# Will this change to a Trainium2 kernel pass its check?

The kernel runs 4 model parts in a row (lintf, samvit, mingru, tinystar) on the 8 cores of one Trainium2 chip. It is written with Tile and Bass and kept as a source tree under src/, which a build step joins into one file. The check builds it, runs it in the instruction-level simulator with the race detector on, and compares the outputs with a reference. The source before the change passes.

## The change

~~~diff
--- a/src/common/section.py
+++ b/src/common/section.py
@@ -5,7 +5,7 @@
         self.engine, self.sem, self.done, self.n, self.passed = engine, sem, done, 0, {}
         self.serial = name == "pool"
     def wait(self, *marks):
-        for lane, n in filter(None, marks):
+        for lane, n in sorted(filter(None, marks), key=lambda m: m[0] is not self):
             if self.passed.get(id(lane), 0) < n:
                 self.engine.wait_ge(lane.sem, n)
                 self.passed[id(lane)] = n
--- a/src/common/vectors.py
+++ b/src/common/vectors.py
@@ -42,6 +42,6 @@
     tp = bank(k, b, [P, P], BF)
     m = mm.transposes(s.pe, [(tp, k.t[f"vec_{layer}"][:])], k.t["ident"][:])
     cols = k.t[f"cols_{layer}"]
-    s.dve.tensor_copy(cols[:], tp[:, 0 : COLUMNS[layer]], after=[m])
     s.holds(k.t[f"vec_{layer}"], cols, k.t["ident"], k.banks[b])
+    return s.dve.tensor_copy(cols[:], tp[:, 0 : COLUMNS[layer]], after=[m])
 
--- a/src/mingru/stats.py
+++ b/src/mingru/stats.py
@@ -3,10 +3,10 @@
 from src.common.kit import ACT, OP, P
 from src.mingru import plan
 from src.mingru.config import EPS, KT, WIDTH
-def fold_gain(k, s):
+def fold_gain(k, s, cols):
     w = k.w["min_w3"]
     for kt in range(KT):
-        s.dve.tensor_scalar(w[:, kt], w[:, kt], vectors.column(k, "mingru_g_a", kt), None, OP.mult)
+        s.dve.tensor_scalar(w[:, kt], w[:, kt], vectors.column(k, "mingru_g_a", kt), None, OP.mult, after=[cols])
     s.dve.tensor_scalar(k.t["min_halfb"][:], vectors.column(k, "mingru_b_f"), 1.5, 0.5, OP.add, OP.mult)
     s.holds(k.slot_of["min_w3"], k.t["min_halfb"], k.t["cols_mingru"])
 def normed(k, s, m):
--- a/src/schedule.py
+++ b/src/schedule.py
@@ -40,7 +40,6 @@
         groups[16:16] = [tin_loads.past(ins, "k"), tin_loads.past(ins, "v")]
         take = Stream(k, groups, ORDER).take
         setup.first(k, take)
-        take(2)
         setup.zeros(k)
         lintf(k, take)
         samvit(k, take)
@@ -107,16 +106,14 @@
     take(6)
     first_half_output(k)
     tables.use(k, "gelu")
+    with section(k, "min_gain") as s:
+        stats.fold_gain(k, s, vectors.columns(k, s, "mingru", 0))
+    with section(k, "tin_pair_keys") as s:
+        tin_keys.pair_keys(k, s)
     with section(k, "sam_mlp") as s:
         sam_second.mlp(k, s)
     exchange.pair_swap(k, "sums", [(k.t["sam_recv"][:], k.t["sam_send"][:])])
-    with section(k, "tin_pair_keys") as s:
-        tin_keys.pair_keys(k, s)
     tables.use(k, "ln_exp")
-    with section(k, "min_cols") as s:
-        vectors.columns(k, s, "mingru", 0)
-    with section(k, "min_gain") as s:
-        stats.fold_gain(k, s)
 def mingru(k, take):
     with section(k, "sam_finish") as s:
         stats.normed(k, s, sam_second.finish(k, s, 4))
--- a/src/setup.py
+++ b/src/setup.py
@@ -7,10 +7,10 @@
     for name in vectors.ROWS:
         k.dve.memset(k.t[f"vec_{name}"][:], 0.0)
     vectors.load(k, "first", k.act)
-    pid, x = k.sp.partition_id(), k.t["lin_x"]
-    for half in range(2):
-        k.sp.dma_start(out=x[half * 64 : half * 64 + 64, :], in_=k.ins["lintf_x"][ds(pid * 64 + half * 512, 64), :])
-    take(1, queue=k.act)
+    pid = k.sp.partition_id()
+    rows = k.ins["lintf_x"][:, :].rearrange("(h r) n -> h r n", h=2)[:, ds(pid * 64, 64), :]
+    k.sp.dma_start(out=k.t["lin_x"][:], in_=rows)
+    take(3)
     tables.use(k, "ln_exp")
     vectors.load(k, "lintf", k.act)
     with section(k, "consts") as s:
~~~

## Review

The change touches section.py wait order, vectors.columns return value, fold_gain, the order of sections in schedule.py and the lintf_x load in setup.py. What do the wait and section code in src/common/section.py do with marks and holds?

~~~text
$ cat -n src/common/section.py | sed -n '1,80p'
1	from contextlib import contextmanager
2	NAMES = ("pe", "act", "dve", "pool")
3	class Lane:
4	    def __init__(self, name, engine, sem, done):
5	        self.engine, self.sem, self.done, self.n, self.passed = engine, sem, done, 0, {}
6	        self.serial = name == "pool"
7	    def wait(self, *marks):
8	        for lane, n in filter(None, marks):
9	            if self.passed.get(id(lane), 0) < n:
10	                self.engine.wait_ge(lane.sem, n)
11	                self.passed[id(lane)] = n
12	    def count(self, inst, last=()):
13	        inst.then_inc(self.sem, 1)
14	        self.n += 1
15	        if last:
16	            self.done.setdefault((self.sem, self.n), []).extend(t[:] for t in last)
17	        return self, self.n
18	    def __getattr__(self, name):
19	        call = getattr(self.engine, name)
20	        def counted(*args, after=(), last=(), **kw):
21	            self.wait(*after, (self, self.n) if self.serial else None)
22	            return self.count(call(*args, **kw), last)
23	        return counted
24	class Section:
25	    def __init__(self, k):
26	        self.done, self.held = {}, []
27	        self.lanes = [Lane(n, getattr(k, n), k.sems[n], self.done) for n in NAMES]
28	        self.pe, self.act, self.dve, self.pool = self.lanes
29	    def holds(self, *tensors):
30	        self.held += [t[:] for t in tensors]
31	    def close(self):
32	        for lane in self.lanes:
33	            if lane.n:
34	                self.done.setdefault((lane.sem, lane.n), []).extend(self.held)
35	@contextmanager
36	def section(k, name):
37	    s = Section(k)
38	    with k.tc.tile_critical(name=name, done=s.done):
39	        yield s
40	        s.close()
~~~

Lane.wait emits one wait_ge per mark not yet passed, and only a serial lane (pool) adds its own mark; close() puts held tensors on the last count of each lane with a count. What sections and takes does src/schedule.py order around setup and in lintf?

~~~text
$ cat -n src/schedule.py | sed -n '1,80p'
1	from contextlib import ExitStack
2	from src import outputs, setup
3	from src.common import arena, consts, exchange, rows, tables, vectors
4	from src.common.kit import Kit
5	from src.common.ring import Ring
6	from src.common.section import section
7	from src.common.stream import Stream
8	from src.lintf import loads as lin_loads
9	from src.lintf import mix, norm_in, query, state
10	from src.lintf import plan as lin_plan
11	from src.lintf import second as lin_second
12	from src.mingru import gates, own, stats
13	from src.mingru import loads as min_loads
14	from src.mingru import plan as min_plan
15	from src.mingru import second as min_second
16	from src.samvit import attention as sam_attention
17	from src.samvit import bias as sam_bias
18	from src.samvit import loads as sam_loads
19	from src.samvit import plan as sam_plan
20	from src.samvit import project_in
21	from src.samvit import second as sam_second
22	from src.tinystar import attention as tin_attention
23	from src.tinystar import keys as tin_keys
24	from src.tinystar import loads as tin_loads
25	from src.tinystar import plan as tin_plan
26	from src.tinystar import queries
27	from src.tinystar import second as tin_second
28	SLOTS = 16
29	FLAT = "p a b -> p (a b)"
30	ORDER = [*range(16), 0, 6, 7, 8, 9, 10, 11, 12, 13, 1, 2]
31	PLANS = (consts.PLAN, vectors.PLAN, lin_plan.TENSORS, sam_plan.TENSORS, min_plan.TENSORS, tin_plan.TENSORS)
32	def run(tc, ins, outs):
33	    with ExitStack() as es:
34	        k = Kit(tc, ins, outs)
35	        es.enter_context(arena.placed(k, PLANS, SLOTS, min_plan.APART))
36	        k.gathers = outputs.gathers(k)
37	        es.enter_context(exchange.opened(k, k.gathers))
38	        es.enter_context(tc.manual_schedule())
39	        groups = [*lin_loads.loads(ins), *sam_loads.loads(ins), *min_loads.loads(ins), *tin_loads.loads(ins)]
40	        groups[16:16] = [tin_loads.past(ins, "k"), tin_loads.past(ins, "v")]
41	        take = Stream(k, groups, ORDER).take
42	        setup.first(k, take)
43	        take(2)
44	        setup.zeros(k)
45	        lintf(k, take)
46	        samvit(k, take)
47	        mingru(k, take)
48	        tinystar(k, take)
49	def lintf(k, take):
50	    with section(k, "lin_in") as s:
51	        state.run(k, s, norm_in.run(k, s, norm_in.stats(k, s)))
52	    exchange.all_gather(k, "state", k.t["lin_parts"][:], k.t["lin_part"][:].rearrange(FLAT), "R p c -> S p R c")
53	    take(7, sent="lin_part")
54	    with section(k, "lin_q") as s:
55	        query.run(k, s)
56	    with section(k, "sam_bias_in") as s:
57	        sam_bias.prepare(k, s)
58	    vectors.load(k, "samvit", k.pool)
59	    vectors.load(k, "mingru", k.pool)
60	    with section(k, "cols_lintf") as s:
61	        vectors.columns(k, s, "lintf", 2)
62	    k.filler = sam_bias.filler(k)
63	    with section(k, "lin_attend1") as s:
64	        x2 = lin_second.output(k, s, 1, mix.mixed(k, s, 1, mix.state(k, s)))
65	        ready = lin_second.normed(k, s, 1, *x2)
66	        tables.use(k, "gelu")
67	        ring = Ring(*lin_plan.REST[1]["ring"])
68	        sam_bias.collect(k, s, ring)
69	        lin_second.down(k, s, ring, 1, x2[0], lin_second.up(k, s, ring, ready))
70	    tables.use(k, "ln_exp")
71	    with section(k, "cols_samvit") as s:
72	        vectors.columns(k, s, "samvit", 3)
73	def first_half_mixed(k):
74	    with section(k, "lin_mixed0") as s:
75	        mix.mixed(k, s, 0)
76	def first_half_output(k):
77	    with section(k, "lin_output0") as s:
78	        lin_second.output(k, s, 0, None)
79	def first_half_norm(k):
80	    with section(k, "lin_norm0") as s:
~~~

What stands in src/schedule.py from line 80 on, around the moved min_cols, min_gain and tin_pair_keys sections?

~~~text
$ cat -n src/schedule.py | sed -n '81,160p'
81	        lin_second.normed(k, s, 0, None, None)
82	def first_half_mlp(k):
83	    with section(k, "lin_mlp0") as s:
84	        ring = Ring(*lin_plan.REST[0]["ring"])
85	        marks = lin_second.up(k, s, ring)
86	        tables.use(k, "ln_exp")
87	        m = lin_second.down(k, s, ring, 0, None, marks)
88	        rows.to_rows(k, s, k.t["lin_y0"], k.t["lin_rows0"][:], lin_plan.REST[0]["rows"], [m])
89	        s.holds(k.t["lin_rows0"])
90	def samvit(k, take):
91	    with section(k, "sam_norm") as s:
92	        project_in.normed(k, s)
93	    with section(k, "sam_kv") as s:
94	        project_in.keys_values(k, s)
95	    exchange.pair_swap(k, "kv", [(k.t["sam_k"][:, 1], k.t["sam_k"][:, 0]), (k.t["sam_v"][64:128, :], k.t["sam_v"][0:64, :])])
96	    take(4)
97	    with section(k, "sam_q") as s:
98	        project_in.queries(k, s)
99	        rows.to_rows(k, s, k.t["lin_y1"], k.t["lin_rows1"][:], lin_plan.REST[1]["rows"])
100	        s.holds(k.t["lin_rows1"], k.t["lin_y1"])
101	    outputs.send(k, "y0", 1)
102	    vectors.load(k, "tinystar", k.pool)
103	    first_half_mixed(k)
104	    with section(k, "sam_attention") as s:
105	        sam_second.attend(k, s, sam_attention.run(k, s))
106	    exchange.pair_swap(k, "hidden_in", [(k.t["sam_hh"][:, 1], k.t["sam_hh"][:, 0])])
107	    take(6)
108	    first_half_output(k)
109	    tables.use(k, "gelu")
110	    with section(k, "sam_mlp") as s:
111	        sam_second.mlp(k, s)
112	    exchange.pair_swap(k, "sums", [(k.t["sam_recv"][:], k.t["sam_send"][:])])
113	    with section(k, "tin_pair_keys") as s:
114	        tin_keys.pair_keys(k, s)
115	    tables.use(k, "ln_exp")
116	    with section(k, "min_cols") as s:
117	        vectors.columns(k, s, "mingru", 0)
118	    with section(k, "min_gain") as s:
119	        stats.fold_gain(k, s)
120	def mingru(k, take):
121	    with section(k, "sam_finish") as s:
122	        stats.normed(k, s, sam_second.finish(k, s, 4))
123	    exchange.all_gather(k, "normed", k.t["min_h"][:], k.t["min_sh"][:].rearrange(FLAT), "R p c -> S p R c")
124	    exchange.all_gather(k, "x", k.t["min_x"][:], k.t["sam_y"][:, 0:4, :].rearrange(FLAT), "R p c -> S p R c")
125	    take(1, arrived="min_h")
126	    first_half_norm(k)
127	    tables.use(k, "silu")
128	    with section(k, "sam_rows") as s:
129	        rows.to_rows(k, s, k.t["sam_y"], k.t["sam_rows"][:], sam_plan.ROWS)
130	        s.holds(k.t["sam_y"], k.t["sam_rows"], k.t["ident"])
131	    with section(k, "tin_cols") as s:
132	        vectors.columns(k, s, "tinystar", 1)
133	    with section(k, "tin_turn") as s:
134	        tin_keys.turn(k, s, range(6))
135	    with section(k, "min_gates") as s:
136	        gates.run(k, s)
137	    tables.use(k, "gelu")
138	    exchange.all_to_all(k, "z", k.t["min_z"][:], k.t["min_zs"][:].rearrange(FLAT), "R p (S c) -> S p R c")
139	    take(4, sent="min_zs")
140	    with section(k, "min_own") as s:
141	        own.run(k, s)
142	    first_half_mlp(k)
143	    outputs.send(k, "y1")
144	    outputs.send(k, "y0", 0)
145	    with section(k, "tin_pair_values") as s:
146	        tin_keys.pair_values(k, s)
147	    take(2)
148	    outputs.store(k, "y1")
149	    outputs.store(k, "y0")
150	    with section(k, "min_attend") as s:
151	        min_second.attend(k, s)
152	    with section(k, "min_mlp") as s:
153	        min_second.mlp(k, s)
154	    tables.use(k, "ln_exp")
155	def tinystar(k, take):
156	    with section(k, "tin_attention") as s:
157	        ready = queries.normed(k, s)
158	        q = queries.spread_heads(k, s, ready)
159	        mk, mv = queries.new_key_value(k, s)
160	        p = tin_attention.probabilities(k, s, tin_attention.maxima(k, s, q, mk))
~~~

Hazards named from the printed schedule: the min_w3 slot may still belong to weights that sam_mlp reads; bank 0 of the mingru columns may overlap live banks; a DVE copy to read edge now lies inside one section; the take move may reorder queues; tin_pair_keys moves ahead of sam_mlp. How does Stream issue groups and which queue does it use?

~~~text
$ cat -n src/common/stream.py | sed -n '1,60p'
1	from math import prod
2	from src.common.arena import SLOT
3	from src.common.kit import P
4	RUN = 512
5	SEMS = 4
6	PATTERNS = {1: ("p (a) -> p a",), 2: ("p (a b) -> p a b",), 3: ("p (a b c) -> p a b c",)}
7	def whole(src, *shape):
8	    return [(lambda v: v, src)], shape
9	def strips(src, *shape):
10	    n = shape[-1]
11	    return [(lambda v, c=c: v[:, :, c : min(c + RUN, n)], src[:, :, c : min(c + RUN, n)]) for c in range(0, n, RUN)], shape
12	def cols(w, lo=0, hi=None):
13	    hi = w.shape[1] if hi is None else hi
14	    return strips(w[:, lo:hi].rearrange("(k p) n -> p k n", p=P), w.shape[0] // P, hi - lo)
15	def rows(w, lo, hi):
16	    return strips(w[lo * P : hi * P, :].rearrange("(k p) n -> p k n", p=P), hi - lo, w.shape[1])
17	def side_by_side(*ws):
18	    kk, n = ws[0].shape
19	    pieces = [(lambda v, i=i: v[:, :, i, :], w[:, :].rearrange("(k p) n -> p k n", p=P)) for i, w in enumerate(ws)]
20	    return pieces, (kk // P, len(ws), n)
21	class Stream:
22	    def __init__(self, k, groups, order):
23	        self.k, self.groups, self.order, self.next = k, list(groups), order, 0
24	        self.sems = [k.tc.alloc_semaphore(f"load{i}") for i in range(SEMS)]
25	        self.gates = k.tc.alloc_semaphore("gate")
26	    def load(self, queue):
27	        k, i, group, sem = self.k, self.order[self.next], self.groups[self.next], self.sems[self.next % SEMS]
28	        slot, at, n, done = k.slots[i], 0, 0, {}
29	        with k.tc.tile_critical(name=f"load{self.next}", done=done):
30	            for name, (pieces, shape) in group:
31	                size = prod(shape)
32	                view = slot[:, at : at + size].rearrange(*PATTERNS[len(shape)], **dict(zip("abc", shape)))
33	                for select, src in pieces:
34	                    queue.dma_start(out=select(view), in_=src).then_inc(sem, 16)
35	                    n += 16
36	                k.w[name], k.slot_of[name] = view, slot
37	                at += size
38	            assert at <= SLOT, group
39	            done[(sem, n)] = [slot[:]]
40	        self.next += 1
41	    def gate(self, name, sent):
42	        k, t = self.k, self.k.t[name][:]
43	        with k.tc.tile_critical(name=f"gate_{name}", done={(self.gates, 1): [t]}):
44	            (k.sp.clobber_nop if sent else k.sp.keepalive_nop)([k.sp.lower_ap(t)])
45	            k.sp.nop().then_inc(self.gates, 1)
46	    def take(self, n, sent=None, arrived=None, queue=None):
47	        if sent or arrived:
48	            self.gate(sent or arrived, bool(sent))
49	        for _ in range(n):
50	            self.load(queue or self.k.sp)
~~~

The schedule lines show vectors.load on k.pool at lines 58, 59 and 102 and columns with banks 2, 3, 0 and 1. What do the full bodies of vectors.load and vectors.columns touch?

~~~text
$ cat -n src/common/vectors.py | sed -n '1,60p'
1	from src.common import mm
2	from src.common.arena import bank
3	from src.common.kit import BF, F32, P
4	ROWS = {
5	    "first": (("lintf_g_a", 4), ("lintf_b_a", 4), ("lintf_b_k", 4), ("lintf_b_v", 4)),
6	    "lintf": (("lintf_b_q", 4), ("lintf_b_o", 4), ("lintf_g_m", 4), ("lintf_b_m", 4), ("lintf_b_mup", 16), ("lintf_b_mdown", 4)),
7	    "samvit": (("samvit_g_a", 6), ("samvit_b_a", 6), ("samvit_b_q", 6), ("samvit_b_k", 6), ("samvit_b_v", 6), ("samvit_b_o", 6),
8	               ("samvit_g_m", 6), ("samvit_b_m", 6), ("samvit_b_up", 12), ("samvit_b_down", 6)),
9	    "mingru": (("mingru_g_a", 4), ("mingru_b_u", 1), ("mingru_b_f", 1), ("mingru_b_o", 4), ("mingru_g_m", 4)),
10	    "tinystar": (("tinystar_g_a", 6), ("tinystar_b_a", 6), ("tinystar_b_q", 6), ("tinystar_b_kk", 1), ("tinystar_b_vv", 1), ("tinystar_b_o", 6),
11	                 ("tinystar_g_m", 6), ("tinystar_b_m", 6), ("tinystar_b_up", 3), ("tinystar_b_down", 6)),
12	}
13	COLUMNS = {"first": 8, "lintf": 16, "samvit": 48, "mingru": 14, "tinystar": 40}
14	PLACE = {name: (layer, sum(n for _, n in rows[:i])) for layer, rows in ROWS.items() for i, (name, _) in enumerate(rows)}
15	def load(k, layer, queue):
16	    vec, sem, done, n = k.t[f"vec_{layer}"], k.sems["vectors_pool" if queue is k.pool else "vectors"], {}, 0
17	    with k.tc.tile_critical(name=f"vec_{layer}", done=done):
18	        for name, rows in ROWS[layer]:
19	            at = PLACE[name][1]
20	            if name[:-1] in k.ins:
21	                pieces = [(vec[at : at + 1, c * 64 : c * 64 + 64], k.ins[name[:-1]][None, :]) for c in range(2)]
22	            else:
23	                pieces = [(vec[at : at + rows, :], k.ins[name].rearrange("(c n) -> c n", n=P))]
24	            for dst, src in pieces:
25	                queue.dma_start(out=dst, in_=src).then_inc(sem, 16)
26	                n += 16
27	        done[(sem, n)] = [vec[:]]
28	def column(k, name, chunk=0):
29	    layer, at = PLACE[name]
30	    return k.t[f"cols_{layer}"][:, at + chunk : at + chunk + 1]
31	def spread(k, name, lo, hi, n):
32	    layer, at = PLACE[name]
33	    return k.t[f"cols_{layer}"][:, at + lo : at + hi].unsqueeze(2).broadcast_to([P, hi - lo, n])
34	def bias_mm(k, out, name, chunk, n):
35	    layer, at = PLACE[name]
36	    return out, k.t[f"vec_{layer}"][:], k.t["ident"][:, at + chunk : at + chunk + 1].broadcast_to([P, n])
37	def bias_row_mm(k, out, name, chunk, m):
38	    layer, at = PLACE[name]
39	    return out, k.t["ident"][:, at + chunk : at + chunk + 1].broadcast_to([P, m]), k.t[f"vec_{layer}"][:]
40	PLAN = [("const", f"vec_{layer}", [P, P], BF) for layer in ROWS] + [("const", f"cols_{layer}", [P, n], F32) for layer, n in COLUMNS.items()]
41	def columns(k, s, layer, b):
42	    tp = bank(k, b, [P, P], BF)
43	    m = mm.transposes(s.pe, [(tp, k.t[f"vec_{layer}"][:])], k.t["ident"][:])
44	    cols = k.t[f"cols_{layer}"]
45	    s.dve.tensor_copy(cols[:], tp[:, 0 : COLUMNS[layer]], after=[m])
46	    s.holds(k.t[f"vec_{layer}"], cols, k.t["ident"], k.banks[b])
~~~

The diff shows that the new min_gain section precedes sam_mlp. Where do min_w3 and slot_of occur over the whole of src?

~~~text
$ grep -rnE 'min_w3|slot_of|APART' src
src/tinystar/queries.py:24:    s.holds(h, qs, q, k.t["swap"], k.t["ident"], k.t["vec_tinystar"], k.slot_of["tin_wq"], k.banks[plan.SWAP])
src/tinystar/queries.py:34:    s.holds(kn, vn, k.slot_of["tin_wkk"])
src/tinystar/attention.py:68:    s.holds(vn, rinv, mix, tmp, p, k.t["ones"], k.t["swap"], k.slot_of["tin_k"], *(k.banks[b] for b in (plan.MIX, plan.ACROSS)))
src/tinystar/keys.py:24:    s.holds(slot, k.slot_of[name])
src/tinystar/keys.py:27:    tail = pair_up(k, s, "tin_k", k.slot_of["lin_wo"])
src/tinystar/keys.py:41:    s.holds(kt, tt, k.t["ident"], k.slot_of["lin_wo"], *(k.banks[b] for b in plan.TURN))
src/tinystar/keys.py:43:    tail = pair_up(k, s, "tin_v", k.slot_of["tin_k"])
src/tinystar/second.py:14:    s.holds(y, mix, x2, x2b, hn, *(k.t["tin_" + n] for n in ("sq", "c", "t", "rstd")), k.slot_of["tin_wo"])
src/tinystar/second.py:25:    s.holds(k.t["tin_hh"], hid, part, k.t["ident"], k.t["vec_tinystar"], k.slot_of["tin_up0"])
src/samvit/project_in.py:21:    s.holds(h, k_all, v_all, k.t["ident"], k.t["vec_samvit"], k.slot_of["sam_wk"], k.slot_of["sam_wv"], *(k.banks[b] for b in plan.V))
src/samvit/project_in.py:28:    s.holds(h, q, k.t["ident"], k.t["vec_samvit"], k.slot_of["sam_wq"], k.banks[plan.Q])
src/samvit/second.py:14:    s.holds(y, mix, x2, x2b, hh, *(k.t["sam_" + n] for n in ("sq", "c", "t", "rstd")), k.slot_of["sam_wo"])
src/samvit/second.py:26:    s.holds(hh, hid, x2, own, k.t["ident"], k.t["vec_samvit"], *(k.slot_of[n] for n in ("sam_up0", "sam_up1", "sam_down0", "sam_down1")))
src/schedule.py:35:        es.enter_context(arena.placed(k, PLANS, SLOTS, min_plan.APART))
src/common/kit.py:13:        self.t, self.banks, self.w, self.slot_of, self.filler = {}, [], {}, {}, None
src/common/stream.py:36:                k.w[name], k.slot_of[name] = view, slot
src/mingru/gates.py:7:    h, w = k.t["min_h"], k.w["min_w3"]
src/mingru/gates.py:11:    s.holds(h, k.slot_of["min_w3"])
src/mingru/stats.py:7:    w = k.w["min_w3"]
src/mingru/stats.py:11:    s.holds(k.slot_of["min_w3"], k.t["min_halfb"], k.t["cols_mingru"])
src/mingru/plan.py:29:APART = [(("lin_x2", "lin_hn", "lin_hid", "lin_y0"), ("min_own", "min_zs")), (("lin_x2", "lin_hn"), ("min_th", "min_feed", "min_side", "min_keep", "min_shut", "min_trail"))]
src/mingru/loads.py:3:    yield [("min_w3", side_by_side(*(ins["mingru_w_" + c] for c in "yuf")))]
src/mingru/second.py:14:    s.holds(z, own, x2, x2b, *(k.t["min_" + n] for n in ("sq", "t", "rstd", "hm")), k.slot_of["min_wo"])
src/mingru/second.py:28:    s.holds(h, act, hid, x2, y, *(k.slot_of[f"min_{n}"] for n in ("gate0", "gate1", "gate2", "down0", "down1")))
src/lintf/query.py:16:    s.holds(h, q, k.t["lin_min"], k.t["vec_lintf"], k.t["ident"], k.slot_of["lin_wq"], k.banks[plan.Q])
src/lintf/state.py:33:    s.holds(k.t["lin_h"], kk, v, part, tmp, k.t["vec_first"], k.t["ident"], k.slot_of["lin_wk"], *(k.banks[b] for b in (plan.K, plan.V, *plan.STATE)))
src/lintf/second.py:13:    s.holds(x, mix, x2, x2b, k.t["ident"], k.t["vec_lintf"], k.slot_of["lin_wo"])
src/lintf/second.py:25:    s.holds(h, hid, k.t["ident"], k.t["vec_lintf"], k.slot_of["lin_up0"], k.slot_of["lin_up1"])
src/lintf/second.py:32:    s.holds(hid, y, k.t["lin_x2"], k.t["ident"], k.t["vec_lintf"], k.slot_of["lin_down0"], k.slot_of["lin_down1"])
~~~

The stream lines show loads issued in the order of the groups. Which groups does src/samvit/loads.py yield?

~~~text
$ grep -rnE 'yield|range|return|def past' src/samvit/loads.py
4:        yield [("sam_w" + w, cols(ins["samvit_w_" + w]))]
5:    yield [("sam_wo", cols(ins["samvit_w_o"]))]
6:    for i in range(2):
7:        yield [(f"sam_up{i}", cols(ins["samvit_w_up"], i * 768, i * 768 + 768))]
8:    for i in range(2):
9:        yield [(f"sam_down{i}", rows(ins["samvit_w_down"], i * 6, i * 6 + 6))]
~~~

The slot grep showed min_w3 as the first mingru group. Which groups do the lintf loads yield ahead of the samvit ones?

~~~text
$ grep -rnE 'yield|range|return|def ' src/lintf/loads.py
2:def loads(ins):
3:    yield [("lin_wk", cols(ins["lintf_w_k"])), ("lin_wv", cols(ins["lintf_w_v"]))]
4:    yield [("lin_wq", cols(ins["lintf_w_q"])), ("lin_wo", cols(ins["lintf_w_o"]))]
5:    for i in range(2):
6:        yield [(f"lin_up{i}", cols(ins["lintf_w_mup"], i * 1024, i * 1024 + 1024))]
7:    for i in range(2):
8:        yield [(f"lin_down{i}", rows(ins["lintf_w_mdown"], i * 8, i * 8 + 8))]
~~~

The diff shows sam_mlp following the moved sections. Which engines, banks and slots do sam_second.mlp, attend and finish use?

~~~text
$ cat -n src/samvit/second.py | sed -n '1,60p'
1	from src.common import gelu, mm, norm, project
2	from src.common.kit import OP
3	from src.common.ring import Ring
4	from src.samvit import plan
5	from src.samvit.config import EPS, FOLD, HT, KT, N, WIDTH
6	def attend(k, s, mixed):
7	    y, mix, x2, x2b, hh = (k.t[n] for n in ("lin_y1", "sam_mix", "sam_x2", "sam_x2b", "sam_hh"))
8	    residual = lambda m: (k.t["ident"][:], y[:, FOLD[m], :])
9	    w = mm.column_blocks([k.w["sam_wo"]], KT)
10	    out, m = project.project(k, s, plan.OUT, w, lambda kt: mix[:, kt, :], KT, KT, N, "samvit_b_o", residual, ready=lambda kt: [mixed])
11	    xb, xf = project.split_sum(k, s, "sam", out, plan.OUT, [m])
12	    idle = (3, 4, plan.MLP[0])
13	    norm.feature_norm(k, s, "sam", x2[:], x2b[:], hh[:, 0], range(KT), WIDTH, EPS, "samvit_g_m", "samvit_b_m", plan.NORM_M, (xf, xb), idle)
14	    s.holds(y, mix, x2, x2b, hh, *(k.t["sam_" + n] for n in ("sq", "c", "t", "rstd")), k.slot_of["sam_wo"])
15	    s.holds(*(k.t[n] for n in ("ident", "ones", EPS, "vec_samvit", "cols_samvit")))
16	def mlp(k, s):
17	    hh, hid, x2, own, send = (k.t["sam_" + n] for n in ("hh", "hid", "x2", "own", "send"))
18	    up = mm.column_blocks([k.w["sam_up0"], k.w["sam_up1"]], 6)
19	    down = mm.row_blocks([k.w["sam_down0"], k.w["sam_down1"]], 6)
20	    ring = Ring(*plan.MLP)
21	    marks = gelu.up(k, s, ring, lambda kt: hh[:, :, kt, :], [None] * KT, up, KT, HT, 2 * N, "samvit_b_up", hid)
22	    for lo, b, out, m in gelu.down(k, s, ring, hid, marks, down, HT, KT, 2 * N, "samvit_b_down", bias_n=N, parts=2):
23	        at = slice(lo, lo + KT // 2)
24	        sent = s.act.copy(send[:, at, :], out[:, :, N : 2 * N], after=[m], last=[send])
25	        ring.free(b, s.dve.tensor_tensor(own[:, at, :], out[:, :, 0:N], x2[:, at, :], OP.add, after=[sent], last=[k.banks[b]]))
26	    s.holds(hh, hid, x2, own, k.t["ident"], k.t["vec_samvit"], *(k.slot_of[n] for n in ("sam_up0", "sam_up1", "sam_down0", "sam_down1")))
27	    return sent
28	def finish(k, s, first):
29	    y, own, recv = k.t["sam_y"], k.t["sam_own"], k.t["sam_recv"]
30	    marks = [s.dve.tensor_tensor(y[:, at, :], own[:, at, :], recv[:, at, :], OP.add) for at in (slice(0, first), slice(first, KT))]
31	    s.holds(y, own, recv)
32	    return marks[0]
~~~

The second.py lines show idle banks and project calls whose bank numbers are not printed. Which banks do samvit plan entries MLP, OUT, NORM_M and BIAS name?

~~~text
$ cat -n src/samvit/plan.py | sed -n '1,50p'
1	from src.common.kit import BF, F32, P
2	TENSORS = [
3	    ("odd", "sam_pb", [P, 6, P], BF),
4	    ("odd", "sam_h", [P, 6, 64], BF),
5	    ("recv", "sam_k", [P, 2, 6, 64], BF),
6	    ("recv", "sam_v", [P, 768], BF),
7	    ("odd", "sam_q", [P, 6, P], BF),
8	    ("odd", "sam_mx", [P, 6], F32),
9	    ("odd", "sam_p", [P, 6, P], BF),
10	    ("odd", "sam_pt", [P, 6, P], BF),
11	    ("odd", "sam_hid", [P, 12, P], BF, "sam_p"),
12	    ("odd", "sam_bsels", [96, 6, 184], BF, "sam_p"),
13	    ("odd", "sam_rinv", [P, 6, 64], F32),
14	    ("odd", "sam_t", [P, 6, 64], F32, "sam_rinv"),
15	    ("odd", "sam_brow", [96, 256], BF, "sam_rinv"),
16	    ("odd", "sam_mix", [P, 6, 64], BF),
17	    ("odd", "sam_send", [P, 6, 64], BF, "sam_mix"),
18	    ("odd", "sam_bwin", [96, 2, 120], BF, "sam_mix"),
19	    ("odd", "sam_x2", [P, 6, 64], F32),
20	    ("odd", "sam_a_c", [P, 4, 64], F32, "sam_x2"),
21	    ("odd", "sam_bsel", [96, 184], F32, "sam_x2"),
22	    ("odd", "sam_x2b", [P, 6, 64], BF),
23	    ("odd", "sam_a_sq", [P, 4, 64], BF, "sam_x2b"),
24	    ("odd", "sam_sq", [P, 6, 64], BF),
25	    ("odd", "sam_c", [P, 6, 64], F32),
26	    ("odd", "sam_a_t", [P, 6, 64], F32, "sam_c"),
27	    ("odd", "sam_own", [P, 6, 64], F32, "sam_c"),
28	    ("odd", "sam_rstd", [P, 64], F32),
29	    ("odd", "sam_bpair", [96, 6], F32, "sam_rstd"),
30	    ("odd", "sam_a_rstd", [P, 64], F32, "sam_rstd"),
31	    ("odd", "min_xt", [P, 4, 320], BF, "sam_x2"),
32	    ("recv", "sam_hh", [P, 2, 6, 64], BF),
33	    ("recv", "sam_recv", [P, 6, 64], BF),
34	    ("odd", "sam_y", [P, 6, 64], BF),
35	    ("odd", "sam_rows", [64, 768], BF, "sam_q"),
36	    ("odd", "lin_rows0", [64, 512], BF, "sam_pt"),
37	]
38	BIAS = (5, 6)
39	NORM_A, K, V, Q = (4, 5), 6, (7, 4), 5
40	S, PT, DEN, MIX = (6, 7), (4, 5), 0, 1
41	OUT, NORM_M = 2, (3, 0)
42	MLP, ROWS = (4, 5, 6, 7, 1), 2
~~~

The samvit plan shows DEN and NORM_M touching bank 0 and MLP using 4, 5, 6, 7 and 1, so MLP and the mingru columns use different banks. How are the bank 0 accesses in feature_norm released?

~~~text
$ cat -n src/common/norm.py | sed -n '1,50p'
1	from src.common import mm, vectors
2	from src.common.arena import bank
3	from src.common.kit import ACT, OP, P
4	def spread(ap, n, m):
5	    return ap.unsqueeze(1).broadcast_to([P, n, m])
6	def inverse_root(k, s, out, var, scale, eps, after, last=()):
7	    m = s.act.activation(out, var, ACT.Ln, bias=k.t[eps][:], scale=scale, after=after, last=last)
8	    return s.act.activation(out, out, ACT.Exp, scale=-0.5, after=[m])
9	def reciprocal(k, s, out, in_, eps, after, last=()):
10	    m = s.act.activation(out, in_, ACT.Ln, bias=k.t[eps][:] if eps else 0.0, after=after, last=last)
11	    return s.act.activation(out, out, ACT.Exp, scale=-1.0, after=[m])
12	def affine(s, who, out, in_, g, b, after):
13	    if who == "act":
14	        return s.act.activation(out, in_, ACT.Identity, bias=b, scale=g, after=after)
15	    return s.dve.tensor_scalar(out, in_, g, b, OP.mult, OP.add, after=after)
16	def feature_norm(k, s, tag, x, xb, h, kts, width, eps, gain, shift, banks, after, idle=(0, 0, 0)):
17	    _, nd, n = x.shape
18	    nk = len(kts)
19	    sq, t, rstd = k.t[f"{tag}_sq"], k.t[f"{tag}_t"], k.t[f"{tag}_rstd"]
20	    src, m = x, after[0]
21	    if shift is not None:
22	        tot = bank(k, banks[0], [P, n])
23	        m = mm.chain(s.pe, ((tot, k.t["ones"][:], xb[:, kt, :]) for kt in kts), after=[after[1]])
24	        src = k.t[f"{tag}_c"][:]
25	        m = s.dve.scalar_tensor_tensor(src, spread(tot, nd, n), -1.0 / width, x, OP.mult, OP.add, after=[m, after[0]], last=[k.banks[banks[0]]])
26	        mm.idle(k, s, idle[0], banks[1])
27	    centred = m
28	    m = s.act.activation(sq[:], src, ACT.Square, after=[m])
29	    var = bank(k, banks[1], [P, n])
30	    m = mm.chain(s.pe, ((var, k.t["ones"][:], sq[:, kt, :]) for kt in kts), after=[m], last=[sq])
31	    mm.idle(k, s, idle[1], idle[2])
32	    for lo, hi in ((0, nd), (nd, nk)):
33	        if hi > lo:
34	            g = s.dve.tensor_tensor(t[:, lo:hi, :], src[:, kts[lo] : kts[lo] + hi - lo, :], vectors.spread(k, gain, lo, hi, n), OP.mult, after=[centred])
35	    m = inverse_root(k, s, rstd[:], var, 1.0 / width, eps, [m], last=[k.banks[banks[1]]])
36	    out = h if shift is None else t
37	    m = s.dve.tensor_tensor(out[:, 0:nk, :], t[:, 0:nk, :], spread(rstd[:], nk, n), OP.mult, after=[m, g])
38	    if shift is not None:
39	        m = s.dve.tensor_tensor(h[:, 0:nk, :], t[:, 0:nk, :], vectors.spread(k, shift, 0, nk, n), OP.add, after=[m])
40	    return [m] * nk
~~~

The schedule lines name REST entries from the lintf plan. Which banks does it name, and how does it list lin_x?

~~~text
$ cat -n src/lintf/plan.py | sed -n '1,50p'
1	from src.common.kit import BF, F32, P
2	TENSORS = [
3	    ("even", "lin_x", [P, 512], BF),
4	    ("even", "lin_st", [P, 6], F32),
5	    ("even", "lin_mv", [P, 2], F32),
6	    ("even", "lin_rs", [P, 1], F32),
7	    ("even", "lin_xn", [P, 512], BF),
8	    ("even", "lin_h", [P, 4, P], BF),
9	    ("even", "lin_min", [P, 512], F32),
10	    ("even", "lin_k", [P, 512], BF),
11	    ("even", "lin_v", [P, 4, 129], BF),
12	    ("even", "lin_part", [P, 4, 65], BF),
13	    ("recv", "lin_parts", [P, 8, 260], BF),
14	    ("even", "lin_q", [P, 4, P], BF),
15	    ("even", "lin_sbd", [P, 4, P], BF),
16	    ("even", "lin_ksum", [P, 4, 1], F32),
17	    ("even", "lin_qk", [P, 4, 64], BF),
18	    ("even", "lin_r", [P, 4, 64], F32, "lin_xn"),
19	    ("even", "lin_mix", [P, 4, 64], BF),
20	    ("even", "lin_x2", [P, 4, 64], F32),
21	    ("even", "lin_x2b", [P, 4, 64], BF, "lin_xn"),
22	    ("even", "lin_sq", [P, 4, 64], BF),
23	    ("even", "lin_c", [P, 4, 64], F32, "lin_k"),
24	    ("even", "lin_t", [P, 4, 64], F32, "lin_v"),
25	    ("even", "lin_rstd", [P, 64], F32, "lin_part"),
26	    ("even", "lin_hn", [P, 4, 64], BF),
27	    ("even", "lin_hid", [P, 16, 64], BF, "lin_min"),
28	    ("even", "lin_y0", [P, 4, 64], BF),
29	    ("even", "lin_y1", [P, 4, 64], BF),
30	    ("even", "lin_rows1", [64, 512], BF, "lin_h"),
31	]
32	TP, COLS, K, V, STATE, Q, TOTAL = (0, 1, 4, 5), 7, 2, 3, (4, 5), 6, 7
33	REST = {
34	    1: dict(den=0, num=1, out=2, norm=(3, 4), ring=(7, 5, 6), rows=0),
35	    0: dict(den=0, num=1, out=2, norm=(3, 0), ring=(1, 2, 3), rows=0),
36	}
~~~

Whether a DMA may pair [128, 512] with [2, 64, 512] stays open and is weighed as likely accepted. Does the changed kernel pass the check?

## Verdict

1. section.py line 8: own-lane marks are waited first. Each wait still precedes the instruction, so only the order of waits differs.
2. fold_gain joins the section of columns. The column copy was ordered by the section edge; now columns returns its mark, and after=[cols] makes DVE wait for it. min_halfb follows on the same DVE, behind that wait. holds covers the tensors at the last counts.
3. Bank 0: samvit/plan.py gives MLP banks 4, 5, 6, 7, 1. norm.py line 35 lists NORM_M bank 0 at its Ln read, and columns lists bank 0. The release of DEN was not read and stays open; likely listed.
4. min_w3 is group 14 in slot 14, assuming three samvit weight groups at samvit/loads.py line 4. Takes total 20 both ways before sam_mlp (1+2+7+4+6; 3+7+4+6), so it is loaded.
5. pair_keys writes the lin_wo slot, listed by lin_output0, which still precedes it. It needs only earlier loads, so no cycle is seen.
6. Load 0 moves from the Activation queue to SP; Stream keeps numbers, semaphores and slots.
7. The weightiest risk is the lin_x DMA: [128, 512] from [2, 64, 512], with a dynamic middle slice. Row h*512+pid*64+r reaches partition h*64+r, as before. Acceptance of the unequal ranks was not shown; open, likely accepted.

Forecast: passes.

## The check

~~~text
tile_stack_lintf_samvit_mingru_tinystar.py: 50 modules, 1524 lines
Relative error of output 0 in the simulator: 2.576e-03
Relative error of output 1 in the simulator: 3.557e-03
Relative error of output 2 in the simulator: 4.698e-03
Relative error of output 3 in the simulator: 5.228e-03
1 passed
~~~

## What the pass rests on

The check passed with four relative errors of at most 5.228e-03, so the lin_x DMA with unequal ranks was accepted and no race was reported. The merged min_gain section rests on the mark from columns. Does the check fail when just after=[cols] is taken from fold_gain?

The after=[cols] mark in src/mingru/stats.py makes DVE wait for its own count from the tensor_copy that writes cols_mingru, before the first tensor_scalar reads it. Before the change a section edge ordered the two, and inside one section Tile adds no wait between its instructions, even within an engine. Without the mark, the write of cols_mingru and the reads by the four tensor_scalar instructions and by the min_halfb one are ordered by nothing but issue order on DVE. The race detector should report a RaceCondition on cols_mingru.

~~~diff
--- a/src/mingru/stats.py
+++ b/src/mingru/stats.py
@@ -6,7 +6,7 @@
 def fold_gain(k, s, cols):
     w = k.w["min_w3"]
     for kt in range(KT):
-        s.dve.tensor_scalar(w[:, kt], w[:, kt], vectors.column(k, "mingru_g_a", kt), None, OP.mult, after=[cols])
+        s.dve.tensor_scalar(w[:, kt], w[:, kt], vectors.column(k, "mingru_g_a", kt), None, OP.mult)
     s.dve.tensor_scalar(k.t["min_halfb"][:], vectors.column(k, "mingru_b_f"), 1.5, 0.5, OP.add, OP.mult)
     s.holds(k.slot_of["min_w3"], k.t["min_halfb"], k.t["cols_mingru"])
 def normed(k, s, m):
~~~

The build should succeed, and the run should stop with a RaceCondition on DVE between the tensor_copy at src/common/vectors.py that writes cols_mingru and the first tensor_scalar of fold_gain that reads it.

~~~text
tile_stack_lintf_samvit_mingru_tinystar.py: 50 modules, 1524 lines
E   concourse.bass_interp.WorkerRaceCondition: Worker process crashed during simulation: 2 (exit code 1), 3 (exit code 1), 4 (exit code 1), 5 (exit code 1), 6 (exit code 1), 7 (exit code 1), 8 (exit code 1)
E   Worker 2 raised bass_rust.RaceCondition: Single-core race (core 1)
E   READ(timed_kernel/cols_mingru_108) without proper synchronization with prior op WRITE(timed_kernel/cols_mingru_108) which is DVE instruction #73, but this READ is only synchronized with DVE instructions through #72.
E   Prior Instruction I-1880 : DVE TensorCopy wait:S[lane_pe]>=49 out=[dt.float32@timed_kernel/cols_mingru_108_set:[[14, 128], [1, 14]]] in=[dt.bfloat16@bank0_set:[[1024, 128], [1, 14]]]  update:S[lane_dve]++1 layer=timed_kernel
E   Current Instruction I-1881 : DVE TensorScalarPtr wait:S[load2]>=144 out=[dt.bfloat16@timed_kernel/slot14_245_set:[[4608, 128], [1, 384]]] in=[dt.bfloat16@timed_kernel/slot14_245_set:[[4608, 128], [1, 384]], dt.float32@timed_kernel/cols_mingru_108_set:[[14, 128], [1, 1]]] op0=AluOpType.mult reverse0=False op1=AluOpType.bypass reverse1=False apply_transpose=False is_tensor_scalar_addr=False is_scalar_tensor_tensor=False is_tensor_tensor_scan=False negate_second_output=False  update:S[lane_dve]++1 layer=timed_kernel
E   Prior WRITE AP: PhysicalAccessPattern(ap=[[14, 128], [1, 14]], offset=0, dtype=dt.float32, dynamic_ap_info=None, memref='timed_kernel/cols_mingru_108', memsetref='timed_kernel/cols_mingru_108_set', shape_register=None, bass_ap=None)
E   Current READ AP: PhysicalAccessPattern(ap=[[14, 128], [1, 1]], offset=0, dtype=dt.float32, dynamic_ap_info=None, memref='timed_kernel/cols_mingru_108', memsetref='timed_kernel/cols_mingru_108_set', shape_register=None, bass_ap=None)
E   Shadow view of prior WRITE:919
E   Shadow view of current READ:921
E   Prior Instruction Traceback:
E     File "test_sim_stack_lintf_samvit_mingru_tinystar.py", line 1161, in test_tile_stack_lintf_samvit_mingru_tinystar
E       _rtest()
E     File "test_sim_stack_lintf_samvit_mingru_tinystar.py", line 867, in test_tile_stack_lintf_samvit_mingru_tinystar
E       _ret = tile_stack_lintf_samvit_mingru_tinystar_kernel(tc, ins, outs)
E     File "src/main.py:6, in tile_stack_lintf_samvit_mingru_tinystar_kernel
E       schedule__run(tc, ins, outs)
E     File "src/schedule.py:45, in schedule__run
E       schedule__samvit(k, take)
E     File "src/schedule.py:110, in schedule__samvit
E       mingru_stats__fold_gain(k, s, common_vectors__columns(k, s, "mingru", 0))
E     File "src/common/vectors.py:46, in common_vectors__columns
E       return s.dve.tensor_copy(cols[:], tp[:, 0 : common_vectors__COLUMNS[layer]], after=[m])
E     File "src/common/section.py:22, in counted
E       return self.count(call(*args, **kw), last)
E   Current Instruction Traceback:
E     File "test_sim_stack_lintf_samvit_mingru_tinystar.py", line 1161, in test_tile_stack_lintf_samvit_mingru_tinystar
E       _rtest()
E     File "test_sim_stack_lintf_samvit_mingru_tinystar.py", line 867, in test_tile_stack_lintf_samvit_mingru_tinystar
E       _ret = tile_stack_lintf_samvit_mingru_tinystar_kernel(tc, ins, outs)
E     File "src/main.py:6, in tile_stack_lintf_samvit_mingru_tinystar_kernel
E       schedule__run(tc, ins, outs)
E     File "src/schedule.py:45, in schedule__run
E       schedule__samvit(k, take)
E     File "src/schedule.py:110, in schedule__samvit
E       mingru_stats__fold_gain(k, s, common_vectors__columns(k, s, "mingru", 0))
E     File "src/mingru/stats.py:9, in mingru_stats__fold_gain
E       s.dve.tensor_scalar(w[:, kt], w[:, kt], common_vectors__column(k, "mingru_g_a", kt), None, common_kit__OP.mult)
E     File "src/common/section.py:22, in counted
E       return self.count(call(*args, **kw), last)
E   caused by RuntimeError: in instruction I-1881: OpDebugInfo(OpDebugInfoData { op_name: None, tensorizer_id: None, filename: Some("tile_stack_lintf_samvit_mingru_tinystar.py"), lineno: Some(51), bass_funcname: Some("common_section__Lane.__getattr__.<locals>.counted"), kernel_name: Some("test_tile_stack_lintf_samvit_mingru_tinystar:timed_kernel"), 
E   (The other workers' errors are in this exception's `raised`, and on stderr.)
1 failed
~~~

## Why

In the changed min_gain section, vectors.columns returns the mark of the DVE tensor_copy that writes cols_mingru, and fold_gain in src/mingru/stats.py passes it as after=[cols] to the tensor_scalar instructions that scale min_w3. With that mark the check passed. With it removed, worker 2 raised a RaceCondition: the first tensor_scalar read cols_mingru while synchronized with DVE only through #72, and the write was #73. The runs do not isolate the other edits, such as the wait order in section.py, the single lin_x DMA, the moved loads and the earlier sections. In these runs, issue order on DVE did not order the write and the read of cols_mingru within one section; a section edge between them held before the change, and a wait on the copy's mark held after it.

Read before the verdict: src/common/section.py:1-80, src/schedule.py:1-80, src/schedule.py:81-160, src/common/stream.py:1-60, src/common/vectors.py:1-60, src/samvit/second.py:1-60, src/samvit/plan.py:1-50, src/common/norm.py:1-50, src/lintf/plan.py:1-50.
